# Will this change to a Trainium2 kernel pass its check?

The kernel runs 3 model parts in a row (mamba780, stable3, mt5d) on the 8 cores of one Trainium2 chip. It is written with Tile and Bass and kept as a source tree under src/, which a build step joins into one file. The check builds it, runs it in the instruction-level simulator with the race detector on, and compares the outputs with a reference. The source before the change passes.

## The change

~~~diff
--- a/src/common/arena.py
+++ b/src/common/arena.py
@@ -4,7 +4,7 @@
 KB = 1024
 BANK = 2 * KB
 LIMIT = 212_800
-SIZES = {"keys": 60 * KB, "vals": 60 * KB + 128, "proj": 37 * KB + 512, "inbox": 32_960, "fixed": 18 * KB}
+SIZES = {"keys": 60 * KB, "vals": 60 * KB + 128, "proj": 37 * KB + 512, "inbox": 25 * KB, "fixed": 20 * KB}
 REGIONS = {name: sum(list(SIZES.values())[:i]) for i, name in enumerate(SIZES)}
 assert sum(SIZES.values()) <= LIMIT
 FRAMES = {
@@ -24,6 +24,7 @@
     "stable.tail": ("keys", 48_640),
     "mt5.weights": ("keys", 0),
     "outbox": ("keys", 51_200),
+    "mt5.memory": ("keys", 53_760),
     "mt5.work": ("vals", 0),
 }
 class Frame:
--- a/src/common/banks.py
+++ b/src/common/banks.py
@@ -5,8 +5,8 @@
     "link": (1,), "val": (0,), "mix": (2,), "part": (0, 1, 5, 7), "squares": (3,), "y0": (2,),
     "turn": (6, 7, 3, 4), "s_hT": (0, 5, 1), "project": (2,), "windows": (3, 4, 7, 6), "scores": (5, 0, 1),
     "by_sequence": (3,), "spread": (0, 7, 5), "values": (4, 2), "y1_a": (1,), "y1_r": (7,), "y1_rows": (7,),
-    "gains": (5,), "memT": (5, 6), "mem_keys": (5, 6), "mem_values": (5, 6), "mem_turn": (1,), "stats": (0,),
-    "a_qkv": (1, 2, 3), "a_score": (1, 2), "a_turn": (0,), "mixed": (4, 7), "mixed_turn": (3,), "back": (3, 4),
+    "gains": (5,), "memT": (5, 6), "mem_keys": (5, 6), "mem_values": (5, 6), "mem_turn": (1,), "stats": (0, 5),
+    "a_qkv": (1, 2, 3), "a_score": (1, 2), "a_turn": (0,), "mixed": (4,), "back": (3, 4),
     "c_q": (5,), "c_score": (1, 6), "c_turn": (5, 0), "gate_up": (1, 2), "down": (2,),
 }
 
--- a/src/common/softmax.py
+++ b/src/common/softmax.py
@@ -6,12 +6,15 @@
         self.top, self.low, self.total, self.inv = (frame.tile(f"{name}_{t}", [rows, groups], F4) for t in ("top", "low", "total", "inv"))
         self.prob = frame.tile(name + "_prob", [rows, groups, n], BF)
     def peak(self, g, score):
+        self.k.nc.vector.tensor_reduce(self.top[:, g : g + 1], score, AX.X, OP.max)
+    def lower(self, g):
         one = slice(g, g + 1)
-        self.k.nc.vector.tensor_reduce(self.top[:, one], score, AX.X, OP.max)
         self.k.nc.vector.tensor_scalar(self.low[:, one], self.top[:, one], self.minus, None, OP.mult)
     def exp(self, g, score):
         one = slice(g, g + 1)
         self.k.nc.scalar.activation(self.prob[:, g, :], score, FN.Exp, bias=self.low[:, one], scale=self.scale, accum_out=self.total[:, one])
-    def invert(self):
-        self.k.nc.vector.reciprocal(self.inv[:], self.total[:])
+    def norm(self, g):
+        one = slice(g, g + 1)
+        self.k.nc.vector.reciprocal(self.inv[:, one], self.total[:, one])
+        self.k.nc.vector.tensor_scalar(self.prob[:, g, :], self.prob[:, g, :], self.inv[:, one], None, OP.mult)
 
--- a/src/main.py
+++ b/src/main.py
@@ -4,7 +4,7 @@
 ALL = ("core_a", "core_b", "hbm")
 BY_COLUMN = ("mamba780_w_z", "mamba780_w_dt", "stable3_w_q", "stable3_w_k", "stable3_w_v", "mt5d_w_gate", "mt5d_w_up")
 BY_ENTRY = ("mamba780_dt_bias", "mamba780_a_log", "mamba780_skip", "mamba780_g_o")
-BY_ROW = ("mamba780_w_o", "mt5d_mem")
+BY_ROW = ("mamba780_w_o",)
 BY_HEAD = ("stable3_k_past", "stable3_v_past")
 def input_shard_spec():
     spec = {name: (None, ALL) for name in BY_COLUMN}
--- a/src/mamba780/load.py
+++ b/src/mamba780/load.py
@@ -10,9 +10,8 @@
     act.dma_start(out=m.g_a[:], in_=ins["mamba780_g_a"].rearrange("(p j) -> p j", j=KT))
     act.dma_start(out=m.w_dt[:], in_=ins["mamba780_w_dt"].rearrange("(p j) n -> p j n", j=KT))
     state = ins["mamba780_w_u"].rearrange("(p j) n -> p j n", j=KT)[:, 0:FIRST_ROWS, WIDE:]
+    m.dt_bias, m.a_log = (row_to_all(k, m.work, n, ins["mamba780_" + n], BF, queue=act) for n in ("dt_bias", "a_log"))
     act.dma_start(out=m.w_state[0][:], in_=state)
-    m.mem = m.work.tile("mem", list(ins["mt5d_mem"].shape), BF)
-    act.dma_start(out=m.mem[:], in_=ins["mt5d_mem"][:, :])
 def load_weights(k, m):
     ins = k.ins
     wu = ins["mamba780_w_u"].rearrange("(p j) n -> p j n", j=KT)
@@ -25,13 +24,11 @@
         (m.w_o, pieces(m.w_o[:], ins["mamba780_w_o"].rearrange("(c p) n -> p c n", p=P), 1)),
     )
 def load_small(k, m):
-    act, pool, ins, w = k.nc.scalar, k.nc.gpsimd, k.ins, m.work
+    act, ins, w = k.nc.scalar, k.ins, m.work
     m.taps_own = w.tile("taps_own", [TAPS, OWN], BF)
     m.taps_state = w.tile("taps_state", [TAPS, NU * P - OWN], BF)
     act.dma_start(out=m.taps_state[:], in_=ins["mamba780_taps"][:, WIDE:])
     m.g_o = w.tile("g_o", [NCH, P], BF)
     act.dma_start(out=m.g_o[:], in_=ins["mamba780_g_o"].rearrange("(c p) -> c p", p=P))
-    m.a_log = row_to_all(k, w, "a_log", ins["mamba780_a_log"], BF)
-    m.dt_bias = row_to_all(k, w, "dt_bias", ins["mamba780_dt_bias"], BF)
-    m.skip = row_to_all(k, w, "skip", ins["mamba780_skip"], BF)
+    m.skip = row_to_all(k, w, "skip", ins["mamba780_skip"], BF, queue=act)
 
--- a/src/mt5d/attend.py
+++ b/src/mt5d/attend.py
@@ -3,7 +3,7 @@
 from src.common.softmax import Softmax
 from src.common.types import BF, F4, FN, OP, P
 from src.mt5d.config import B, HE, MEM, NK, NM, OWN_HEADS, SCALE
-from src.mt5d.norm import column, stats
+from src.mt5d.norm import HALVES, Stats
 HEADS = [slice(h * HE, (h + 1) * HE) for h in range(OWN_HEADS)]
 def project_back(k, d, name, every, w_o, x):
     nc, w = k.nc, d.work
@@ -25,70 +25,80 @@
 def mask(k, d):
     k.nc.gpsimd.memset(d.mask[:], 0.0)
     select(k.nc, d.mask[:], OP.is_ge, MASKED, 1, -1)
-def weigh_values(k, d, soft, pT, v, msg, name):
-    nc = k.nc
-    banks = [k.bank("mixed", [B, HE], F4, h) for h in range(OWN_HEADS)]
+def weigh_values(k, pT, v, msg):
+    ps = k.bank("mixed", [P, B], F4)
     for h, part in enumerate(HEADS):
-        chain(nc, banks[h][:], ((p, v[c][:, part]) for c, p in enumerate(pT[h])))
-    soft.invert()
-    mix = d.work.tile(name + "_mix", [B, P], BF)
-    for h, part in enumerate(HEADS):
-        nc.vector.tensor_scalar(mix[:, part], banks[h][:], soft.inv[:, h : h + 1], None, OP.mult)
-    back = k.bank("mixed_turn", [P, B], BF)
-    flip(k, back[:], mix[:])
-    nc.vector.tensor_copy(msg[:], back[:])
+        chain(k.nc, ps[part, :], ((v[c][:, part], p) for c, p in enumerate(pT[h])))
+    k.nc.vector.tensor_copy(msg[:], ps[:])
 def self_attend(k, d, x, msg, gap):
     nc, w = k.nc, d.work
     xg, sq = w.tile("a_xg", [P, NK, B], BF), w.tile("a_sq", [P, NK, B], BF)
-    nc.vector.tensor_tensor(xg[:], x, d.gain[:, 0:NK].unsqueeze(2).to_broadcast([P, NK, B]), OP.mult)
-    nc.scalar.activation(sq[:], x, FN.Square)
     qps, kps, vps = k.bank("a_qkv", [P, B], F4, 0), k.bank("a_qkv", [P, B], F4, 1), k.bank("a_qkv", [B, P], F4, 2)
-    rstd = stats(k, d, "a", sq)
+    row, col = Stats(k, d, "a", sq), Stats(k, d, "a_col", sq, column=True)
+    for half, part in enumerate(HALVES):
+        nc.scalar.activation(sq[:, part, :], x[:, part, :], FN.Square)
+        gain = d.gain[:, 0:NK][:, part].unsqueeze(2).to_broadcast([P, NK // 2, B])
+        nc.vector.tensor_tensor(xg[:, part, :], x[:, part, :], gain, OP.mult)
+        row.add(half)
+    rstd = row.rstd()
     chain(nc, qps[:], ((d.w_q[:, j, :], xg[:, j, :]) for j in range(NK)))
     chain(nc, kps[:], ((d.w_k[:, j, :], xg[:, j, :]) for j in range(NK)))
-    chain(nc, vps[:], ((xg[:, j, :], d.w_v[:, j, :]) for j in range(NK)))
-    rcol = column(k, d, "a", sq)
+    value = [(xg[:, j, :], d.w_v[:, j, :]) for j in range(NK)]
+    chain(nc, vps[:], value[HALVES[0]], last=False)
     qT, kT, v = w.tile("a_q", [P, B], BF), w.tile("a_k", [P, B], BF), w.tile("a_v", [B, P], BF)
     nc.vector.tensor_tensor(qT[:], qps[:], rstd[:], OP.mult)
     nc.vector.tensor_tensor(kT[:], kps[:], rstd[:], OP.mult)
     score = w.tile("a_score", [B, OWN_HEADS, B], F4)
     soft = Softmax(k, w, "a", B, OWN_HEADS, B, 1.0)
+    banks = [k.bank("a_score", [B, B], F4, h) for h in range(OWN_HEADS)]
     for h, part in enumerate(HEADS):
-        ps = k.bank("a_score", [B, B], F4, h)
-        nc.tensor.matmul(ps[:], lhsT=qT[part, :], rhs=kT[part, :], start=True, stop=True)
-        nc.vector.scalar_tensor_tensor(score[:, h, :], ps[:], SCALE, d.mask[:], OP.mult, OP.add)
+        nc.tensor.matmul(banks[h][:], lhsT=qT[part, :], rhs=kT[part, :], start=True, stop=True)
+    chain(nc, vps[:], value[HALVES[1]], first=False)
+    for half in range(2):
+        col.add(half)
+    rcol = col.rstd()
+    for h in range(OWN_HEADS):
+        nc.vector.scalar_tensor_tensor(score[:, h, :], banks[h][:], SCALE, d.mask[:], OP.mult, OP.add)
         soft.peak(h, score[:, h, :])
+        soft.lower(h)
         soft.exp(h, score[:, h, :])
     nc.vector.tensor_scalar(v[:], vps[:], rcol[:], None, OP.mult)
     gap()
     pps, pT = k.bank("a_turn", [B, OWN_HEADS, B], BF), w.tile("a_pT", [B, OWN_HEADS, B], BF)
     for h in range(OWN_HEADS):
+        soft.norm(h)
         flip(k, pps[:, h, :], soft.prob[:, h, :])
     nc.scalar.copy(pT[:], pps[:])
-    weigh_values(k, d, soft, [[pT[:, h, :]] for h in range(OWN_HEADS)], [v[:]], msg, "a")
+    weigh_values(k, [[pT[:, h, :]] for h in range(OWN_HEADS)], [v[:]], msg)
 def cross_attend(k, d, xb, sq, msg, between):
     nc, w = k.nc, d.work
-    qps = k.bank("c_q", [P, B], F4)
-    chain(nc, qps[:], ((d.w_cq[:, j, :], xb[:, j, :]) for j in range(NK)))
+    qps, col = k.bank("c_q", [P, B], F4), Stats(k, d, "c_col", sq, column=True)
+    for half, part in enumerate(HALVES):
+        chain(nc, qps[:], ((d.w_cq[:, j, :], xb[:, j, :]) for j in range(NK)[part]), first=half == 0, last=half == 1)
+        col.add(half)
     qT = w.tile("c_q", [P, B], BF)
     nc.vector.tensor_copy(qT[:], qps[:])
-    rcol = column(k, d, "c", sq)
+    rcol = col.rstd()
     plus, minus = w.tile("c_plus", [B, 1], F4), w.tile("c_minus", [B, 1], F4)
-    nc.vector.tensor_scalar(minus[:], rcol[:], -SCALE, None, OP.mult)
-    nc.vector.tensor_scalar(plus[:], rcol[:], SCALE, None, OP.mult)
     soft = Softmax(k, w, "c", B, OWN_HEADS, MEM, (plus, minus))
     for h, part in enumerate(HEADS):
         ps = k.bank("c_score", [B, MEM], F4, h)
         for at, n in ((0, 512), (512, MEM - 512)):
             nc.tensor.matmul(ps[:, at : at + n], lhsT=qT[part, :], rhs=d.kT[part, at : at + n], start=True, stop=True)
         soft.peak(h, ps[:])
+        if h == 0:
+            nc.vector.tensor_scalar(minus[:], rcol[:], -SCALE, None, OP.mult)
+            nc.vector.tensor_scalar(plus[:], rcol[:], SCALE, None, OP.mult)
+        soft.lower(h)
         soft.exp(h, ps[:])
-    between()
     pT = w.tile("c_pT", [P, OWN_HEADS, NM, B], BF)
     for h in range(OWN_HEADS):
+        soft.norm(h)
+        if h == 0:
+            between()
         pps = k.bank("c_turn", [P, NM, B], BF, h)
         for c in range(NM):
             flip(k, pps[:, c, :], soft.prob[:, h, c * P : (c + 1) * P])
-        nc.vector.tensor_copy(pT[:, h, :, :], pps[:])
-    weigh_values(k, d, soft, [[pT[:, h, c, :] for c in range(NM)] for h in range(OWN_HEADS)], [d.v[:, c, :] for c in range(NM)], msg, "c")
+        (nc.vector.tensor_copy if h else nc.scalar.copy)(pT[:, h, :, :], pps[:])
+    weigh_values(k, [[pT[:, h, c, :] for c in range(NM)] for h in range(OWN_HEADS)], [d.v[:, c, :] for c in range(NM)], msg)
 
--- a/src/mt5d/config.py
+++ b/src/mt5d/config.py
@@ -5,7 +5,6 @@
 HEAD_CORES = 6
 MEM = 640
 NM = MEM // 128
-OWN_MEM = MEM // 8
 HID = 2048
 OWN_HID = HID // 8
 NH = OWN_HID // 128
--- a/src/mt5d/ffn.py
+++ b/src/mt5d/ffn.py
@@ -2,21 +2,24 @@
 from src.common.pe import chain
 from src.common.types import BF, CORES, F4, FN, OP, P
 from src.mt5d.config import B, GELU_A, GELU_B, NH, NK
-from src.mt5d.norm import stats
+from src.mt5d.norm import HALVES, Stats
 def hidden(k, d, xb, sq, msg, between):
     nc, w = k.nc, d.work
     wide = [P, NH, B]
     xg = w.tile("f_xg", [P, NK, B], BF)
-    for part in (slice(0, 3), slice(3, NK)):
-        gain = d.gain[:, 2 * NK : 3 * NK][:, part].unsqueeze(2).to_broadcast([P, 3, B])
+    ps, stats = [k.bank("gate_up", wide, F4, i) for i in range(2)], Stats(k, d, "m", sq)
+    for t in ps:
+        nc.tensor.matmul(t[:].rearrange("p c b -> p (c b)"), lhsT=k.consts.ident[:], rhs=k.consts.zero[:, 0 : NH * B], start=True, stop=False)
+    for half, part in enumerate(HALVES):
+        gain = d.gain[:, 2 * NK : 3 * NK][:, part].unsqueeze(2).to_broadcast([P, NK // 2, B])
         nc.vector.tensor_tensor(xg[:, part, :], xb[:, part, :], gain, OP.mult)
-    ps = [k.bank("gate_up", wide, F4, i) for i in range(2)]
-    for i, wt in enumerate((d.w_gate, d.w_up)):
-        for c in range(NH):
-            chain(nc, ps[i][:, c, :], ((wt[:, j, c * P : (c + 1) * P], xg[:, j, :]) for j in range(NK)))
-        if i == 0:
-            rstd = stats(k, d, "m", sq)
+        stats.add(half)
+        if half == 1:
+            rstd = stats.rstd()
             between()
+        for i, wt in enumerate((d.w_gate, d.w_up)):
+            for c in range(NH):
+                chain(nc, ps[i][:, c, :], ((wt[:, j, c * P : (c + 1) * P], xg[:, j, :]) for j in range(NK)[part]), first=False, last=half == 1 and c == NH - 1)
     rows = rstd[:].unsqueeze(1).to_broadcast(wide)
     g, u, a, t = (w.tile("f_" + n, wide, F4) for n in "guat")
     nc.vector.tensor_tensor(g[:], ps[0][:], rows, OP.mult)
--- a/src/mt5d/memory.py
+++ b/src/mt5d/memory.py
@@ -1,21 +1,23 @@
 from src.common.pe import chain, flip
-from src.common.types import BF, CORES, F4, P
-from src.mt5d.config import NK, NM, OWN_MEM
-CUT = 6
-def share(k, mem, msg):
-    ps = k.bank("memT", [P, NK, OWN_MEM], BF)
+from src.common.types import BF, F4, P
+from src.mt5d.config import MEM, NK, NM
+BANKS = ((0, 512), (512, MEM - 512))
+def turn(k, d):
     for j in range(NK):
-        flip(k, ps[:, j, :], mem[:, j * P : (j + 1) * P])
-    k.nc.scalar.copy(msg[:], ps[:])
-def project(k, memT, w, out, bank):
-    for i, (a, b) in enumerate(((0, CUT), (CUT, CORES))):
-        ps = k.bank(bank, [P, b - a, OWN_MEM], F4, i)
-        chain(k.nc, ps[:], ((w[:, j, :], memT[:, a:b, j, :]) for j in range(NK)))
-        k.nc.vector.tensor_copy(out[:, a * OWN_MEM : b * OWN_MEM], ps[:].rearrange("p r n -> p (r n)"))
-def keys(k, d, memT):
-    project(k, memT, d.w_ck, d.kT, "mem_keys")
-def values(k, d, memT):
-    project(k, memT, d.w_cv, d.vT, "mem_values")
+        ps = k.bank("memT", [P, NM, P], BF, j)
+        for c in range(NM):
+            flip(k, ps[:, c, :], d.mem[:, c, j * P : (j + 1) * P])
+        (k.nc.vector.tensor_copy if j % 2 else k.nc.scalar.copy)(d.memT[:, j, :], ps[:].rearrange("p c n -> p (c n)"))
+def project(k, d, w, out, stage, banks=(0, 1)):
+    for i in banks:
+        at, n = BANKS[i]
+        ps = k.bank(stage, [P, n], F4, i)
+        chain(k.nc, ps[:], ((w[:, j, :], d.memT[:, j, at : at + n]) for j in range(NK)))
+        k.nc.vector.tensor_copy(out[:, at : at + n], ps[:])
+def keys(k, d, banks):
+    project(k, d, d.w_ck, d.kT, "mem_keys", banks)
+def values(k, d):
+    project(k, d, d.w_cv, d.vT, "mem_values")
     ps = k.bank("mem_turn", [P, NM, P], BF)
     for c in range(NM):
         flip(k, ps[:, c, :], d.vT[:, c * P : (c + 1) * P])
--- a/src/mt5d/norm.py
+++ b/src/mt5d/norm.py
@@ -1,17 +1,16 @@
 from src.common.norms import rsqrt_mean
 from src.common.pe import chain
-from src.common.types import F4, FN, P
+from src.common.types import F4, P
 from src.mt5d.config import B, D, EPS, NK
-def squares(k, sq, x):
-    for g in range(2):
-        part = slice(3 * g, 3 * g + 3)
-        k.nc.scalar.activation(sq[:, part, :], x[:, part, :], FN.Square)
-def stats(k, d, name, sq):
-    ps = k.bank("stats", [P, B], F4)
-    chain(k.nc, ps[:], ((k.consts.ones[:], sq[:, j, :]) for j in range(NK)))
-    return rsqrt_mean(k, d.work, name, ps[:], D, EPS)
-def column(k, d, name, sq):
-    ps = k.bank("stats", [B, 1], F4)
-    chain(k.nc, ps[:], ((sq[:, j, :], k.consts.ones[:, 0:1]) for j in range(NK)))
-    return rsqrt_mean(k, d.work, name + "_col", ps[:], D, EPS)
+HALVES = (slice(0, NK // 2), slice(NK // 2, NK))
+class Stats:
+    def __init__(self, k, d, name, sq, column=False):
+        self.k, self.d, self.name, self.sq, self.column = k, d, name, sq, column
+        self.ps = k.bank("stats", [B, 1] if column else [P, B], F4, column)
+    def add(self, half):
+        ones, blocks = self.k.consts.ones, range(NK)[HALVES[half]]
+        pairs = [(self.sq[:, j, :], ones[:, 0:1]) if self.column else (ones[:], self.sq[:, j, :]) for j in blocks]
+        chain(self.k.nc, self.ps[:], pairs, first=half == 0, last=half == 1)
+    def rstd(self):
+        return rsqrt_mean(self.k, self.d.work, self.name, self.ps[:], D, EPS)
 
--- a/src/mt5d/plan.py
+++ b/src/mt5d/plan.py
@@ -10,9 +10,11 @@
     d.w_o, d.w_co = (f.tile("d_w_" + n, [P, NK, D], BF) for n in ("o", "co"))
     d.w_gate, d.w_up = (f.tile("d_w_" + n, [P, NK, OWN_HID], BF) for n in ("gate", "up"))
     d.w_down = f.tile("d_w_down", [P, HID // P, P], BF)
-    d.tiles = {n: getattr(d, n) for n in ("w_ck", "w_cv", "w_q", "w_k", "w_v", "w_cq", "w_o", "w_co", "w_gate", "w_up", "w_down")}
+    d.mem = f.tile("d_mem", [P, NM, D], BF)
+    d.tiles = {n: getattr(d, n) for n in ("mem", "w_ck", "w_cv", "w_q", "w_k", "w_v", "w_cq", "w_o", "w_co", "w_gate", "w_up", "w_down")}
     d.kT, d.vT = (f.tile(n, [P, MEM], BF) for n in ("d_kT", "d_vT"))
     d.v = f.tile("d_v", [P, NM, P], BF)
+    d.memT = k.arena.frame("mt5.memory").tile("d_memT", [P, NK, MEM], BF)
     return d
 def plan_work(k, d):
     d.work = k.arena.frame("mt5.work")
--- a/src/schedule.py
+++ b/src/schedule.py
@@ -28,10 +28,9 @@
     "cross": ((P, dc.B), BF, False),
     "hidden": ((P, dc.NH * dc.B), BF, False),
     "y2": ((dc.B, P), BF, False),
-    "memT": ((P, dc.NK, dc.OWN_MEM), BF, False),
 }
 def run(k, stack):
-    k.x = x = Exchange(k, stack, MESSAGES, ("mix", "y0", "memT"))
+    k.x = x = Exchange(k, stack, MESSAGES, ("mix", "y0"))
     stack.enter_context(k.tc.manual_schedule(engines={ENG.PE, ENG.DVE, ENG.Activation, ENG.SP}))
     m, s = m_plan(k), s_plan.plan(k)
     switch(k, LOGS)
@@ -46,7 +45,6 @@
     s_norm.weights(k, s)
     soft.masks(k, s)
     mamba(k, m, x)
-    memory.share(k, m.mem, x.mine["memT"])
     s_plan.plan_cache(k, s)
     s_load.load_keys(k, s, 0, 8)
     s_load.load_weights(k, s, (1, 2))
@@ -113,7 +111,7 @@
         values.values(k, s, i, x.mine[f"heads{i}"])
         x.gather(f"heads{i}")
     k.stream.hold(x.ready(f"heads{i}"))
-    k.stream.load(*d_load.parts(k, d, "w_q", "w_k", "w_v", "w_ck"))
+    k.stream.load(*d_load.parts(k, d, "mem", "w_q", "w_k", "w_v", "w_ck"))
     return d
 def decoder(k, s, d, x):
     d_load.load_small(k, d)
@@ -126,29 +124,31 @@
         s_out.out_a(k, s, i, got)
     k.nc.vector.tensor_copy(x.mine["y1a"][:], s.a_ps[:])
     y1 = x.gather("y1a")
-    memT = x.gather("memT")
+    memory.turn(k, d)
     every = s_out.join(k, d.work, heads, x.cc.last_trigger)
     k.stream.hold(x.mark("y1a"))
-    k.stream.load(*d_load.parts(k, d, "w_cv", "w_o", "w_cq"))
+    k.stream.load(*d_load.parts(k, d, "w_o", "w_cv", "w_cq"))
     x0 = y1[:, 0 : dc.NK, :]
-    attend.self_attend(k, d, x0, x.mine["self"], lambda: memory.keys(k, d, memT))
+    attend.self_attend(k, d, x0, x.mine["self"], lambda: memory.keys(k, d, (1,)))
     mixed = x.gather("self")
-    k.stream.hold(x.mark("self"))
+    k.stream.hold(x.ready("self"))
     k.stream.load(*d_load.parts(k, d, "w_co"), *s_load.parts_out(k, s, 0), *d_load.parts(k, d, "w_gate", "w_up"))
-    memory.values(k, d, memT)
+    memory.keys(k, d, (0,))
+    memory.values(k, d)
     d_load.fold(k, d, 1, (d.w_cq,))
     x1, x1b, sq, keep = attend.project_back(k, d, "a", mixed, d.w_o, x0)
     attend.cross_attend(k, d, x1b, sq, x.mine["cross"], keep)
     mixed = x.gather("cross")
-    s_out.out_r(k, s, every, 0)
-    k.stream.hold(x.mark("cross"))
-    k.stream.load(*d_load.parts(k, d, "w_down"), *s_load.parts_out(k, s, 1))
+    warm(k, 8)
+    k.stream.hold(x.ready("cross"))
+    k.stream.load(*s_load.parts_out(k, s, 1), *d_load.parts(k, d, "w_down"))
     x2, x2b, sq, keep = attend.project_back(k, d, "c", mixed, d.w_co, x1)
     ffn.hidden(k, d, x2b, sq, x.mine["hidden"], lambda: switch(k, TANH))
     hid = x.gather("hidden")
     keep()
     ffn.residual(k, d, x2)
-    s_out.out_r(k, s, every, 1)
+    for half in range(2):
+        s_out.out_r(k, s, every, half)
     k.nc.scalar.copy(x.mine["y1r"][:], s.r_ps[:])
     seen = x.mark("hidden")
     s_norm.store(k, s, seen)
~~~

## Review

The diff changes SIZES and FRAMES in src/common/arena.py (REGIONS is computed from SIZES) and adds the frame mt5.memory at keys 53,760. The first question is how a frame is placed, how its end is bounded, and which other frames start near that offset.

~~~text
$ cat -n src/common/arena.py | sed -n '1,70p'
1	from math import prod
2	from src.common.banks import PLAN
3	from src.common.types import SIZE
4	KB = 1024
5	BANK = 2 * KB
6	LIMIT = 212_800
7	SIZES = {"keys": 60 * KB, "vals": 60 * KB + 128, "proj": 37 * KB + 512, "inbox": 32_960, "fixed": 18 * KB}
8	REGIONS = {name: sum(list(SIZES.values())[:i]) for i, name in enumerate(SIZES)}
9	assert sum(SIZES.values()) <= LIMIT
10	FRAMES = {
11	    "fixed": ("fixed", 0),
12	    "inbox": ("inbox", 0),
13	    "mamba.front": ("keys", 0),
14	    "mamba.back": ("vals", 0),
15	    "stable.weights": ("proj", 0),
16	    "stable.keys": ("keys", 0),
17	    "stable.early": ("vals", 53_760),
18	    "stable.spent": ("inbox", 0),
19	    "stable.scores": ("proj", 0),
20	    "stable.vals": ("vals", 0),
21	    "stable.w_oR": ("proj", 25_600),
22	    "stable.w_oA": ("proj", 12_800),
23	    "stable.probs": ("proj", 6_144),
24	    "stable.tail": ("keys", 48_640),
25	    "mt5.weights": ("keys", 0),
26	    "outbox": ("keys", 51_200),
27	    "mt5.work": ("vals", 0),
28	}
29	class Frame:
30	    def __init__(self, arena, name, skip):
31	        self.arena, self.name = arena, name
32	        region, first = FRAMES[name]
33	        self.base, self.size = REGIONS[region], SIZES[region]
34	        self.top = first + skip
35	    def tile(self, name, shape, dtype):
36	        at = self.top
37	        self.top += -(-prod(shape[1:]) * SIZE[dtype] // 32) * 32
38	        assert self.top <= self.size, f"frame {self.name}: {name} ends at {self.top} of {self.size}"
39	        return self.arena.sbuf.tile(shape, dtype, name=name, offset=self.base + at)
40	class Arena:
41	    def __init__(self, tc, stack):
42	        self.sbuf = stack.enter_context(tc.sbuf_pool(name="arena", bufs=1))
43	        self.psum = stack.enter_context(tc.psum_pool(name="banks", bufs=1))
44	    def frame(self, name, skip=0):
45	        return Frame(self, name, skip)
46	    def bank(self, stage, shape, dtype, n=0):
47	        number = PLAN[stage][n % len(PLAN[stage])]
48	        return self.psum.tile(shape, dtype, name=f"ps_{stage}", offset=number * BANK)
~~~

Frame.tile bounds a tile by its region and by nothing else (arena.py lines 35 to 39), so neighbours in keys are not checked there. Following the plan.py hunk: which tiles stand in mt5.weights, in which order, and do they stay below 51,200 and 53,760?

~~~text
$ cat -n src/mt5d/plan.py | sed -n '1,60p'
1	from src.common.types import BF, F4, P
2	from src.mt5d.config import B, D, HEAD_CORES, HID, MEM, NK, NM, OWN_HID
3	class Decoder:
4	    pass
5	def plan(k):
6	    d = Decoder()
7	    d.mine = k.pid % HEAD_CORES
8	    f = k.arena.frame("mt5.weights")
9	    d.w_ck, d.w_cv, d.w_q, d.w_k, d.w_v, d.w_cq = (f.tile("d_w_" + n, [P, NK, P], BF) for n in ("ck", "cv", "q", "k", "v", "cq"))
10	    d.w_o, d.w_co = (f.tile("d_w_" + n, [P, NK, D], BF) for n in ("o", "co"))
11	    d.w_gate, d.w_up = (f.tile("d_w_" + n, [P, NK, OWN_HID], BF) for n in ("gate", "up"))
12	    d.w_down = f.tile("d_w_down", [P, HID // P, P], BF)
13	    d.tiles = {n: getattr(d, n) for n in ("w_ck", "w_cv", "w_q", "w_k", "w_v", "w_cq", "w_o", "w_co", "w_gate", "w_up", "w_down")}
14	    d.kT, d.vT = (f.tile(n, [P, MEM], BF) for n in ("d_kT", "d_vT"))
15	    d.v = f.tile("d_v", [P, NM, P], BF)
16	    return d
17	def plan_work(k, d):
18	    d.work = k.arena.frame("mt5.work")
19	    d.mask = d.work.tile("a_mask", [B, B], F4)
~~~

From the FRAMES table in arena.py lines 10 to 28: where is each frame opened, and with which skip?

~~~text
$ grep -rnE 'frame\(|^[A-Z_, ]+ = [^{(]*$' src
src/stable3/config.py:1:B = 96
src/stable3/config.py:2:FIRST = 32
src/stable3/config.py:3:D = 2560
src/stable3/config.py:4:HEADS, OWN_HEADS, E = 32, 4, 80
src/stable3/config.py:5:OWN = OWN_HEADS * E
src/stable3/config.py:6:SCALE = 0.111803399
src/stable3/config.py:7:EPS = 1e-6
src/stable3/config.py:8:TURN = 10
src/stable3/config.py:9:NA, NB = 8, 4
src/stable3/config.py:10:START_B, START_C = 1024, 1536
src/stable3/config.py:11:SHI, SLO = 32, 4
src/stable3/config.py:12:PAIRS = B // 2
src/stable3/config.py:13:BLOCKS = 5
src/stable3/config.py:14:UNITS = 2 * SLO
src/stable3/config.py:15:PAD = 128
src/stable3/config.py:16:VHI, VLO, TWO = 16, 8, 2
src/stable3/config.py:17:G = B // TWO
src/stable3/config.py:18:COLS_A, COLS_R, START_R = 128, 192, 1024
src/stable3/config.py:19:BEYOND = 64
src/stable3/config.py:21:KEY_CHUNK, VAL_CHUNK = 12, 6
src/stable3/plan.py:4:SLOT = KEY_CHUNK * SLO * E * 2
src/stable3/plan.py:9:    proj, early = k.arena.frame("stable.weights"), k.arena.frame("stable.early")
src/stable3/plan.py:11:    s.spent = k.arena.frame("stable.spent")
src/stable3/plan.py:21:    s.val_frame = k.arena.frame("stable.vals")
src/stable3/plan.py:23:    s.keys = [k.arena.frame("stable.keys", skip=SLOT * (n - 1 - i)).tile(f"keys{i}", [P, KEY_CHUNK * SLO * E], BF) for i in range(n)]
src/stable3/plan.py:30:    s.tail = k.arena.frame("stable.tail")
src/stable3/plan.py:31:    s.s_sb = k.arena.frame("stable.scores").tile("s_sb", [P, PAIRS, UNITS * OWN_HEADS], F4)
src/stable3/plan.py:32:    f = k.arena.frame("stable.probs")
src/stable3/plan.py:34:    f = k.arena.frame("stable.w_oR")
src/stable3/plan.py:36:    s.w_oA = k.arena.frame("stable.w_oA").tile("s_w_oA", [E, HEADS, COLS_A], BF)
src/stable3/scores.py:8:BANKS = 3
src/stable3/scores.py:9:PER = PAIRS // BANKS
src/stable3/keys.py:6:PER = KEY_CHUNK // 2
src/mamba780/config.py:1:T = 128
src/mamba780/config.py:2:D = 1536
src/mamba780/config.py:3:KT = D // 128
src/mamba780/config.py:4:HEADS, HE = 48, 64
src/mamba780/config.py:5:OWN_HEADS = HEADS // 8
src/mamba780/config.py:6:OWN = OWN_HEADS * HE
src/mamba780/config.py:7:NCH = OWN // 128
(84 lines in all)
~~~

With NK and D still unread, plan.py lines 9 to 15 give no end yet, but stable.tail (keys 48,640) is open too in src/stable3/plan.py line 30. Which tiles does src/stable3/plan.py place in stable.tail, stable.keys and the inbox region?

~~~text
$ cat -n src/stable3/plan.py | sed -n '1,60p'
1	from src.common.types import BF, F4, P
2	from src.mamba780.config import T
3	from src.stable3.config import B, COLS_A, COLS_R, D, E, G, HEADS, KEY_CHUNK, NA, NB, G_PIECES, OWN, OWN_HEADS, PAD, PAIRS, SLO, START_C, TWO, UNITS, VAL_CHUNK, VLO
4	SLOT = KEY_CHUNK * SLO * E * 2
5	class Stable:
6	    pass
7	def plan(k):
8	    s = Stable()
9	    proj, early = k.arena.frame("stable.weights"), k.arena.frame("stable.early")
10	    s.work = early
11	    s.spent = k.arena.frame("stable.spent")
12	    s.turns = k.fixed
13	    s.w = [[proj.tile(f"w_{c}{b}", [P, n, OWN], BF) for b, n in (("A", NA), ("B", NB), ("C", NA))] for c in "qkv"]
14	    s.x = k.fixed.tile("s_x", [T, START_C + COLS_R], BF)
15	    s.xn = early.tile("s_xn", [T, D - 1024], BF)
16	    s.hT = k.fixed.tile("s_hT", [P, NA + NB + NA, B], BF)
17	    s.kv = k.fixed.tile("s_kv", [B, 2, OWN_HEADS, E], F4)
18	    s.q_pad = early.tile("q_pad", [B, OWN_HEADS, PAD + E + PAD], BF)
19	    return s
20	def plan_cache(k, s):
21	    s.val_frame = k.arena.frame("stable.vals")
22	    n = B // KEY_CHUNK
23	    s.keys = [k.arena.frame("stable.keys", skip=SLOT * (n - 1 - i)).tile(f"keys{i}", [P, KEY_CHUNK * SLO * E], BF) for i in range(n)]
24	    s.vals = []
25	def plan_vals(k, s, n):
26	    for i in range(len(s.vals), len(s.vals) + n):
27	        pad = 64 if i == G // VAL_CHUNK - 1 else 0
28	        s.vals.append(s.val_frame.tile(f"vals{i}", [P, VAL_CHUNK * VLO * E + pad], BF))
29	def plan_late(k, s):
30	    s.tail = k.arena.frame("stable.tail")
31	    s.s_sb = k.arena.frame("stable.scores").tile("s_sb", [P, PAIRS, UNITS * OWN_HEADS], F4)
32	    f = k.arena.frame("stable.probs")
33	    s.p = [f.tile(f"p_diag{i}", [P, TWO * OWN_HEADS, VLO, g1 - g0], BF) for i, (g0, g1) in enumerate(G_PIECES)]
34	    f = k.arena.frame("stable.w_oR")
35	    s.w_oR = [f.tile(f"s_w_oR{i}", [E, HEADS // 2, COLS_R], BF) for i in range(2)]
36	    s.w_oA = k.arena.frame("stable.w_oA").tile("s_w_oA", [E, HEADS, COLS_A], BF)
~~~

The frame list above ends after 40 lines. Where are the frames outside stable3 opened, and where are tiles placed in s.tail, s.spent, the inbox and the outbox, whose neighbours the diff moves?

~~~text
$ grep -rnE '\.frame\(|tail|spent|inbox|outbox|^(B|D|HID|NK|CORES|P) = |^B, |d\.mem\b' src
src/stable3/soft.py:5:    nc, w = k.nc, s.tail
src/stable3/soft.py:25:    nc, w = k.nc, s.tail
src/stable3/config.py:1:B = 96
src/stable3/config.py:3:D = 2560
src/stable3/values.py:5:    s.v_new = s.tail.tile("v_new", [B, OWN_HEADS, P], BF)
src/stable3/project.py:29:    nc, w = k.nc, s.spent
src/stable3/plan.py:9:    proj, early = k.arena.frame("stable.weights"), k.arena.frame("stable.early")
src/stable3/plan.py:11:    s.spent = k.arena.frame("stable.spent")
src/stable3/plan.py:21:    s.val_frame = k.arena.frame("stable.vals")
src/stable3/plan.py:23:    s.keys = [k.arena.frame("stable.keys", skip=SLOT * (n - 1 - i)).tile(f"keys{i}", [P, KEY_CHUNK * SLO * E], BF) for i in range(n)]
src/stable3/plan.py:30:    s.tail = k.arena.frame("stable.tail")
src/stable3/plan.py:31:    s.s_sb = k.arena.frame("stable.scores").tile("s_sb", [P, PAIRS, UNITS * OWN_HEADS], F4)
src/stable3/plan.py:32:    f = k.arena.frame("stable.probs")
src/stable3/plan.py:34:    f = k.arena.frame("stable.w_oR")
src/stable3/plan.py:36:    s.w_oA = k.arena.frame("stable.w_oA").tile("s_w_oA", [E, HEADS, COLS_A], BF)
src/stable3/scores.py:19:    s.q = [s.spent.tile(f"q_win{c}", [P, len(mine), OWN_HEADS, PAIRS], BF) for c, mine in enumerate(by_block())]
src/mamba780/config.py:2:D = 1536
src/mamba780/plan.py:7:    f, b = k.arena.frame("mamba.front"), k.arena.frame("mamba.back")
src/schedule.py:95:    x.open(k.arena.frame("outbox"))
src/common/kern.py:9:        self.fixed = self.arena.frame("fixed")
src/common/arena.py:7:SIZES = {"keys": 60 * KB, "vals": 60 * KB + 128, "proj": 37 * KB + 512, "inbox": 32_960, "fixed": 18 * KB}
src/common/arena.py:12:    "inbox": ("inbox", 0),
src/common/arena.py:18:    "stable.spent": ("inbox", 0),
src/common/arena.py:24:    "stable.tail": ("keys", 48_640),
src/common/arena.py:26:    "outbox": ("keys", 51_200),
src/common/exchange.py:7:        inbox = k.arena.frame("inbox")
src/common/exchange.py:10:        self.got = {n: inbox.tile("in_" + n, list(s) if trade else [s[0], CORES, *s[1:]], d) for n, (s, d, trade) in shapes.items()}
src/common/types.py:8:P = 128
src/common/types.py:9:CORES = 8
src/mt5d/config.py:1:B = 96
src/mt5d/config.py:2:D = 768
src/mt5d/config.py:3:NK = D // 128
src/mt5d/config.py:9:HID = 2048
src/mt5d/plan.py:8:    f = k.arena.frame("mt5.weights")
src/mt5d/plan.py:18:    d.work = k.arena.frame("mt5.work")
~~~

The diff removes the message memT and its gather from src/schedule.py. In which order do loads, gathers and plans stand in that file, since the decoder weights and the new d_mem land in keys?

~~~text
$ cat -n src/schedule.py | sed -n '12,91p'
12	from src.mt5d import load as d_load
13	from src.mt5d import plan as d_plan
14	from src.stable3 import config as sc
15	from src.stable3 import keys, scores, soft, values
16	from src.stable3 import load as s_load
17	from src.stable3 import norm as s_norm
18	from src.stable3 import out as s_out
19	from src.stable3 import plan as s_plan
20	from src.stable3 import project as s_project
21	MESSAGES = {
22	    "mix": ((mc.T, CORES, mc.MIX), F4, True),
23	    "y0": ((mc.T, mc.MSG), F4, False),
24	    **{f"heads{i}": ((sc.E, sc.OWN_HEADS, sc.TWO * (b - a)), BF, False) for i, (a, b) in enumerate(sc.PARTS)},
25	    "y1a": ((P, sc.B), BF, False),
26	    "y1r": ((sc.B, sc.COLS_R), BF, False),
27	    "self": ((P, dc.B), BF, False),
28	    "cross": ((P, dc.B), BF, False),
29	    "hidden": ((P, dc.NH * dc.B), BF, False),
30	    "y2": ((dc.B, P), BF, False),
31	    "memT": ((P, dc.NK, dc.OWN_MEM), BF, False),
32	}
33	def run(k, stack):
34	    k.x = x = Exchange(k, stack, MESSAGES, ("mix", "y0", "memT"))
35	    stack.enter_context(k.tc.manual_schedule(engines={ENG.PE, ENG.DVE, ENG.Activation, ENG.SP}))
36	    m, s = m_plan(k), s_plan.plan(k)
37	    switch(k, LOGS)
38	    scores.prepare(k, s)
39	    m_load.load_first(k, m)
40	    m_load.load_small(k, m)
41	    m_load.load_weights(k, m)
42	    s_load.load_weights(k, s, (0,))
43	    k.consts = Consts(k)
44	    decay.triangles(k, m)
45	    s_load.load_small(k, s)
46	    s_norm.weights(k, s)
47	    soft.masks(k, s)
48	    mamba(k, m, x)
49	    memory.share(k, m.mem, x.mine["memT"])
50	    s_plan.plan_cache(k, s)
51	    s_load.load_keys(k, s, 0, 8)
52	    s_load.load_weights(k, s, (1, 2))
53	    keys.turn(k, s, range(2))
54	    out.out(k, m, x.got["mix"], x.mine["y0"])
55	    y0 = x.gather("y0")
56	    s_plan.plan_vals(k, s, 7)
57	    s_load.load_vals(k, s, 0)
58	    keys.turn(k, s, range(2, 8))
59	    warm(k, 6)
60	    d = stable(k, s, x, y0)
61	    decoder(k, s, d, x)
62	    x.finish()
63	def mamba(k, m, x):
64	    warm(k, 8)
65	    norm.norm(k, m)
66	    project.project_dt(k, m)
67	    small.columns(k, m)
68	    decay.steps_begin(k, m)
69	    k.nc.vector.memset(m.uT[:, :, 0 : mc.TAPS - 1], 0.0)
70	    small.diagonals(k, m, (0, 1, 2))
71	    project.project_u(k, m, (0, 1, 2), k.nc.vector.tensor_copy)
72	    small.diagonals(k, m, (3, 4))
73	    decay.steps_end(k, m)
74	    project.project_u(k, m, (3, 4), k.nc.scalar.copy)
75	    conv.conv(k, m, (0, 1, 2))
76	    conv.conv(k, m, (3, 4))
77	    decay.fade(k, m)
78	    small.diagonal_skip(k, m)
79	    mix.values(k, m)
80	    mix.link(k, m)
81	    project.project_z(k, m, (0, 1, 2))
82	    conv.gate(k, m)
83	    switch(k, LOGS)
84	    mix.mix(k, m, x.mine["mix"])
85	    x.trade("mix")
86	def stable(k, s, x, y0):
87	    vec, act = k.nc.vector.tensor_copy, k.nc.scalar.copy
88	    s_norm.norm(k, s, y0)
89	    s_project.project(k, s, 0)
90	    s_norm.rows(k, s, y0)
91	    scores.begin(k, s)
~~~

Printed values settle one part: the weights with d_mem end at keys 49,408 (9,216 + 18,432 + 6,144 + 4,096 + 7,680 + 2,560 + 1,280), over stable.tail at 48,640. Open hazards: d_v over tail, outbox against d_memT, the smaller inbox with stable.spent, semaphore holds, shared banks, engine order. Which sizes does the exchange place, and how do ready and mark wait?

~~~text
$ cat -n src/common/exchange.py | sed -n '1,80p'
1	from concourse import mybir
2	from src.common.types import CORES
3	BEHIND = mybir.DependencyInfo(mybir.DependencyClass.NoSync, mybir.DependencyReason.DATA)
4	GROUP = [list(range(CORES))]
5	class Exchange:
6	    def __init__(self, k, stack, shapes, early):
7	        inbox = k.arena.frame("inbox")
8	        self.k, self.shapes, self.mine = k, shapes, {}
9	        self.open(k.fixed, early)
10	        self.got = {n: inbox.tile("in_" + n, list(s) if trade else [s[0], CORES, *s[1:]], d) for n, (s, d, trade) in shapes.items()}
11	        self.cc = stack.enter_context(k.tc.collective(replica_groups=GROUP, shared_outs=[t[:] for t in self.got.values()], sems=len(shapes) + 1))
12	        *sems, self.local = self.cc.sems
13	        self.sem = dict(zip(shapes, sems))
14	        self.sent = 0
15	    def open(self, frame, names=None):
16	        for n, (shape, dtype, _) in self.shapes.items():
17	            if n in (names or set(self.shapes) - set(self.mine)):
18	                self.mine[n] = frame.tile("out_" + n, list(shape), dtype)
19	    def _send(self, name, behind=None, **pattern):
20	        mine, got = self.mine[name], self.got[name]
21	        n = self.cc.remote_dma_broadcast_einops(got[:], mine[:], remote_sem=self.sem[name], local_sem=self.local, **pattern)
22	        if behind is not None:
23	            self.k.tc.add_manual_dep(self.cc.last_trigger.ins, behind.ins.name, BEHIND, reason="no transfer beside a more urgent one")
24	        self.sent += self.k.nc.gpsimd.remote_dma_broadcast_local_sem_inc
25	        self.cc.wait_inc(self.sem[name], n, acquire=[got[:]])
26	        return got
27	    def gather(self, name, behind=None):
28	        free = " ".join("abcd"[: len(self.mine[name].shape) - 1])
29	        return self._send(name, behind, repeat=f"R p {free} -> S p R {free}")
30	    def trade(self, name):
31	        free = " ".join("abcd"[: len(self.mine[name].shape) - 2])
32	        return self._send(name, rearrange=f"R p S {free} -> S p R {free}")
33	    def mark(self, name):
34	        return self._touch("seen_" + name, self.got[name])
35	    def ready(self, name):
36	        return self._touch("sent_" + name, self.mine[name])
37	    def _touch(self, name, tile):
38	        dims = "abcd"[: len(tile.shape) - 1]
39	        one = tile[(slice(None),) + (slice(0, 1),) * len(dims)].rearrange(f"p {' '.join(dims)} -> p ({' '.join(dims)})")
40	        spot = self.k.fixed.tile(name, [tile.shape[0], 1], tile.dtype)
41	        return self.k.nc.gpsimd.tensor_copy(spot[:], one)
42	    def finish(self):
43	        self.cc.wait_inc(self.local, self.sent, acquire_for_writing=[t[:] for t in self.mine.values()], block_collective=True)
~~~

The hunk in src/mt5d/plan.py puts mem into d.tiles and the schedule hunk loads it by d_load.parts. Which source layout and pieces does that loader give a name?

~~~text
$ cat -n src/mt5d/load.py | sed -n '1,60p'
1	from concourse import bass
2	from src.common.pe import flip
3	from src.common.stream import pieces
4	from src.common.types import BF, F4, OP, P
5	from src.mt5d.config import NK
6	def load_small(k, d):
7	    d.gains = k.fixed.tile("d_gains", [3 * NK, P], BF)
8	    for i, name in enumerate(("g_a", "g_c", "g_m")):
9	        k.nc.gpsimd.dma_start(out=d.gains[i * NK : (i + 1) * NK, :], in_=k.ins["mt5d_" + name].rearrange("(j p) -> j p", p=P))
10	def parts(k, d, *names):
11	    loads = []
12	    for name in names:
13	        tile = d.tiles[name]
14	        cols = bass.ds(d.mine * P, P) if tile.shape[2] == P else slice(None)
15	        src = k.ins["mt5d_" + name].rearrange("(j p) n -> p j n", p=P)[:, :, cols]
16	        loads.append((tile, pieces(tile[:], src, -(-1536 // tile.shape[2]))))
17	    return loads
18	def gain_columns(k, d):
19	    ps = k.bank("gains", [P, 3 * NK], BF)
20	    flip(k, ps[:], d.gains[:])
21	    d.gain = k.fixed.tile("d_gain", [P, 3 * NK], F4)
22	    k.nc.vector.tensor_copy(d.gain[:], ps[:])
23	def fold(k, d, which, tiles):
24	    for t in tiles:
25	        for j in range(NK):
26	            k.nc.vector.tensor_scalar(t[:, j, :], t[:, j, :], d.gain[:, which * NK + j : which * NK + j + 1], None, OP.mult)
~~~

The spent tiles lie in the inbox that the diff shrinks to 25,600 bytes; scores.py line 19 places q_win there. How many blocks does by_block give, and so how large are these tiles?

~~~text
$ cat -n src/stable3/scores.py | sed -n '1,60p'
1	from src.common.arena import BANK
2	from src.common.banks import PLAN
3	from src.common.pipeline import Pipeline, Step
4	from src.common.types import BF, F4, P, SIZE
5	from src.stable3.config import B, BLOCKS, E, OWN_HEADS, PAD, PAIRS, SHI, SLO, UNITS
6	from src.stable3.keys import PER as KEYS_PER
7	from src.stable3.keys import turned
8	BANKS = 3
9	PER = PAIRS // BANKS
10	def windows():
11	    return [(c, u, PAD + P * c - E * u) for c in range(BLOCKS) for u in range(UNITS) if E * u < P * (c + 1) and E * (u + 1) > P * c]
12	def prepare(k, s):
13	    k.nc.vector.memset(s.q_pad[:], 0.0)
14	def by_block():
15	    todo = windows()
16	    return [[n for n, t in enumerate(todo) if t[0] == c] for c in range(BLOCKS)]
17	def queries(k, s):
18	    nc, todo = k.nc, windows()
19	    s.q = [s.spent.tile(f"q_win{c}", [P, len(mine), OWN_HEADS, PAIRS], BF) for c, mine in enumerate(by_block())]
20	    pick = k.consts.ident[0:B, 0:B].rearrange("b (a x) -> b x a", x=2)
21	    rounds = len(PLAN["windows"])
22	    banks = [k.bank("windows", [P, 2, OWN_HEADS, PAIRS], F4, n) for n in range(rounds)]
23	    steps, pieces = [], []
24	    def step(c, part, act):
25	        ps, first = banks[len(steps) % rounds], by_block()[c][0]
26	        part_ps, out = ps[:, 0 : len(part), :, :], s.q[c][:, part[0] - first : part[-1] + 1 - first, :, :]
27	        def fill():
28	            for j, n in enumerate(part):
29	                _, u, at = todo[n]
30	                for h in range(OWN_HEADS):
31	                    last = nc.tensor.matmul(ps[:, j, h, :], lhsT=s.q_pad[:, h, at : at + P], rhs=pick[:, u // SLO, :], start=True, stop=True)
32	            return last
33	        copy = nc.scalar.copy if act else nc.vector.tensor_copy
34	        return Step(len(steps) % rounds, fill, "scalar" if act else "vector", lambda: copy(out, part_ps))
35	    for c, mine in enumerate(by_block()):
36	        for j in range(0, len(mine), 2):
37	            steps.append(step(c, mine[j : j + 2], len(steps) % 2))
38	        pieces.append((len(steps), [s.q[c]]))
39	    Pipeline(k, "window").run(steps, [s.q_pad, k.consts.ident, *banks], pieces)
40	def begin(k, s):
41	    s.score_ps = [k.bank("scores", [P, PER, UNITS * OWN_HEADS], F4, g) for g in range(BANKS)]
42	    for ps in s.score_ps:
43	        k.nc.tensor.matmul(ps[:].rearrange("p a c -> p (a c)"), lhsT=k.consts.ident[:], rhs=k.consts.zero, start=True, stop=False)
44	def scores(k, s, others, keep, other_tiles):
45	    nc, todo = k.nc, windows()
46	    others = list(others)
47	    every = -(-2 * PER * BLOCKS // len(others))
48	    issued = []
49	    def step(g):
50	        ps = s.score_ps[g]
51	        def fill():
52	            for c, mine in enumerate(by_block()):
53	                u0, n = todo[mine[0]][1], len(mine)
54	                for j in range(PER):
55	                    i = g * PER + j
56	                    last = nc.tensor.matmul(ps[:, j, u0 * OWN_HEADS : (u0 + n) * OWN_HEADS], lhsT=turned(s, i)[:, c, :],
57	                                            rhs=s.q[c][:, :, :, i], start=False, stop=j == PER - 1 and c == BLOCKS - 1)
58	                    issued.append(last)
59	                    if len(issued) % every == 0 and len(others) > 1:
60	                        others.pop(0)()
~~~

Exchange line 10 sizes got by shape, so dropping the last entry memT (8 x 6 x 80 x 2 = 7,680) leaves at most 25,280 of 25,600. q_win needs 4,608. Bank hazard: Stats(column=True) gives n=1, so bank 5, and c_q is bank 5 too, both at 5 x 2,048 by arena.py line 48. How does Tile treat overlapping tiles whose older one is still used?

~~~text
$ grep -rnE 'overlap|released|after release|stale|has been (freed|released|overwritten)' lib/concourse
(library or docs, not printed)
~~~

In the documentation pages, what happens when a pool tile at an explicit offset overlaps an older tile that is accessed again, and what is said of release or deadlock?

~~~text
$ grep -rnE 'overlap|offset=|[Dd]eadlock|release|stale' docs
(library or docs, not printed)
~~~

The lib lines did not show the rule for an older overlapping tile. The line docs/SKILL.md 167 pointed to pool.tile with an offset, and line 169 to programming-models/02-tile.md for waits and compile deadlocks. What does the Tile page say on a tile at an offset over one that is used afterwards?

~~~text
$ grep -rnE 'offset=N|offset=|same bytes|shares? bytes|older tile|earlier tile|Deadlock detected' docs/trainium-docs/programming-models/02-tile.md
(library or docs, not printed)
~~~

The Tile page says that, for tiles placed with an offset in a pool, the first write of one waits for the last use of those written earlier on its bytes. It also says that in a manual_schedule region the compile stops as a deadlock when the slot wanted by one instruction is freed only by an instruction written after it on the same engine. qps and the bank of the c_col statistics come to a wait of that kind: the copy that ends the use of qps needs a PE instruction written after the first write of that bank. What does the check of the changed kernel report?

## Verdict

1. The change gives "stats" banks (0, 5). Stats with column=True passes n=1, and arena.py lines 47-48 place it at 5 x 2,048. "c_q" stays (5,), the same offset. In cross_attend qps and c_col now share bytes.
2. Before, the c_q chain and its tensor_copy preceded column(), which used bank 0. Now the first half of c_q writes qps, col.add(0) writes c_col, and then the second half writes qps again.
3. By the rule of the Tile page for tiles placed with an offset in a pool, the first write of c_col waits for the last use of qps, which is the copy to qT. That copy needs the second half of c_q, which stands behind col.add(0) on PE; schedule.py line 35 keeps PE in written order. This is a cycle, the risk that weighs most, and it fires at the build.
4. Memory: d_v ends at keys 49,408. d_memT takes 53,760 to 61,440, exactly the end. The outbox behind 51,200 was not summed, its message sizes being partly unread. The inbox loses 7,680 bytes of the last message and keeps 25,600, enough for the remaining messages, at most 25,280. Overlapping arena tiles, such as d_v over stable.tail, get their waits from Tile.
5. Holds: ready reads the outgoing tile instead of the received one (exchange.py lines 33-41); stream.py was not read, so this stays open. The zero matmul in ffn.py and the partition halves of "mixed" stay open too, and weigh less than the cycle.

Forecast: deadlock.

## The check

~~~text
tile_stack_mamba780_stable3_mt5d.py: 42 modules, 1414 lines
E   concourse.bass_interp.DeadlockException: Deadlock detected!
E   Tile ps_stats_2644 (needed by I-2648, InstMatmult from src/common/pe.py:5) is waiting for a slot of tag 'offset=10240 bytes=2048 bufs=1 align_bytes=32' of pool 'banks' (bufs=1); all of that tag's slots are held by ps_c_q_2643.
E   If the tiles on a line above must be live at the same time, raise bufs= for their tag or give some of them another tag.
E   If tiles on the same bytes must be live at the same time, give one of them other bytes, for example with offset= or a larger ring window.
Core 0 deadlocked waiting for tile slot ps_stats_2644 (space=PSUM, bytes=262144, tag=Some("offset=10240 bytes=2048 bufs=1 align_bytes=32_banks_98")) in I-2648
(cores stuck: [0]; every core's waits and its program are in check.log)
1 failed
~~~

## Finding the cause

The check stopped at ps_stats waiting for the slot at offset 10,240 held by ps_c_q, which confirms the shared bank 5. To choose another bank for one of them, the full plan is needed: which stages stand on each bank?

~~~text
$ cat -n src/common/banks.py | sed -n '1,30p'
1	PLAN = {
2	    "warm": (4,),
3	    "hT": (0, 6, 7), "dt": (0,), "cols": (5,),
4	    "u_state": (1,), "u_val": (2,), "conv_state": (3,), "conv_val": (4,), "fade": (5, 7), "z": (6,),
5	    "link": (1,), "val": (0,), "mix": (2,), "part": (0, 1, 5, 7), "squares": (3,), "y0": (2,),
6	    "turn": (6, 7, 3, 4), "s_hT": (0, 5, 1), "project": (2,), "windows": (3, 4, 7, 6), "scores": (5, 0, 1),
7	    "by_sequence": (3,), "spread": (0, 7, 5), "values": (4, 2), "y1_a": (1,), "y1_r": (7,), "y1_rows": (7,),
8	    "gains": (5,), "memT": (5, 6), "mem_keys": (5, 6), "mem_values": (5, 6), "mem_turn": (1,), "stats": (0, 5),
9	    "a_qkv": (1, 2, 3), "a_score": (1, 2), "a_turn": (0,), "mixed": (4,), "back": (3, 4),
10	    "c_q": (5,), "c_score": (1, 6), "c_turn": (5, 0), "gate_up": (1, 2), "down": (2,),
11	}
~~~

Beside the bank plan, the order around cross_attend decides which bank is free there. Which banks and callbacks do project_back and cross_attend in the changed file use up to the c_q chain?

~~~text
$ cat -n src/mt5d/attend.py | sed -n '1,80p'
1	from src.common.consts import MASKED, select
2	from src.common.pe import chain, flip
3	from src.common.softmax import Softmax
4	from src.common.types import BF, F4, FN, OP, P
5	from src.mt5d.config import B, HE, MEM, NK, NM, OWN_HEADS, SCALE
6	from src.mt5d.norm import HALVES, Stats
7	HEADS = [slice(h * HE, (h + 1) * HE) for h in range(OWN_HEADS)]
8	def project_back(k, d, name, every, w_o, x):
9	    nc, w = k.nc, d.work
10	    out = w.tile(name + "_x", [P, NK, B], F4)
11	    low = w.tile(name + "_xb", [P, NK, B], BF)
12	    sq = w.tile(name + "_sq", [P, NK, B], BF)
13	    banks = []
14	    for g in range(2):
15	        ps = k.bank("back", [P, 3, B], F4, g)
16	        for i in range(3):
17	            c = 3 * g + i
18	            chain(nc, ps[:, i, :], ((w_o[:, r, c * P : (c + 1) * P], every[:, r, :]) for r in range(NK)))
19	        part = slice(3 * g, 3 * g + 3)
20	        nc.vector.tensor_tensor(low[:, part, :], ps[:], x[:, part, :], OP.add)
21	        nc.scalar.activation(sq[:, part, :], low[:, part, :], FN.Square)
22	        banks.append((part, ps))
23	    keep = lambda: [nc.vector.tensor_tensor(out[:, part, :], ps[:], x[:, part, :], OP.add) for part, ps in banks]
24	    return out, low, sq, keep
25	def mask(k, d):
26	    k.nc.gpsimd.memset(d.mask[:], 0.0)
27	    select(k.nc, d.mask[:], OP.is_ge, MASKED, 1, -1)
28	def weigh_values(k, pT, v, msg):
29	    ps = k.bank("mixed", [P, B], F4)
30	    for h, part in enumerate(HEADS):
31	        chain(k.nc, ps[part, :], ((v[c][:, part], p) for c, p in enumerate(pT[h])))
32	    k.nc.vector.tensor_copy(msg[:], ps[:])
33	def self_attend(k, d, x, msg, gap):
34	    nc, w = k.nc, d.work
35	    xg, sq = w.tile("a_xg", [P, NK, B], BF), w.tile("a_sq", [P, NK, B], BF)
36	    qps, kps, vps = k.bank("a_qkv", [P, B], F4, 0), k.bank("a_qkv", [P, B], F4, 1), k.bank("a_qkv", [B, P], F4, 2)
37	    row, col = Stats(k, d, "a", sq), Stats(k, d, "a_col", sq, column=True)
38	    for half, part in enumerate(HALVES):
39	        nc.scalar.activation(sq[:, part, :], x[:, part, :], FN.Square)
40	        gain = d.gain[:, 0:NK][:, part].unsqueeze(2).to_broadcast([P, NK // 2, B])
41	        nc.vector.tensor_tensor(xg[:, part, :], x[:, part, :], gain, OP.mult)
42	        row.add(half)
43	    rstd = row.rstd()
44	    chain(nc, qps[:], ((d.w_q[:, j, :], xg[:, j, :]) for j in range(NK)))
45	    chain(nc, kps[:], ((d.w_k[:, j, :], xg[:, j, :]) for j in range(NK)))
46	    value = [(xg[:, j, :], d.w_v[:, j, :]) for j in range(NK)]
47	    chain(nc, vps[:], value[HALVES[0]], last=False)
48	    qT, kT, v = w.tile("a_q", [P, B], BF), w.tile("a_k", [P, B], BF), w.tile("a_v", [B, P], BF)
49	    nc.vector.tensor_tensor(qT[:], qps[:], rstd[:], OP.mult)
50	    nc.vector.tensor_tensor(kT[:], kps[:], rstd[:], OP.mult)
51	    score = w.tile("a_score", [B, OWN_HEADS, B], F4)
52	    soft = Softmax(k, w, "a", B, OWN_HEADS, B, 1.0)
53	    banks = [k.bank("a_score", [B, B], F4, h) for h in range(OWN_HEADS)]
54	    for h, part in enumerate(HEADS):
55	        nc.tensor.matmul(banks[h][:], lhsT=qT[part, :], rhs=kT[part, :], start=True, stop=True)
56	    chain(nc, vps[:], value[HALVES[1]], first=False)
57	    for half in range(2):
58	        col.add(half)
59	    rcol = col.rstd()
60	    for h in range(OWN_HEADS):
61	        nc.vector.scalar_tensor_tensor(score[:, h, :], banks[h][:], SCALE, d.mask[:], OP.mult, OP.add)
62	        soft.peak(h, score[:, h, :])
63	        soft.lower(h)
64	        soft.exp(h, score[:, h, :])
65	    nc.vector.tensor_scalar(v[:], vps[:], rcol[:], None, OP.mult)
66	    gap()
67	    pps, pT = k.bank("a_turn", [B, OWN_HEADS, B], BF), w.tile("a_pT", [B, OWN_HEADS, B], BF)
68	    for h in range(OWN_HEADS):
69	        soft.norm(h)
70	        flip(k, pps[:, h, :], soft.prob[:, h, :])
71	    nc.scalar.copy(pT[:], pps[:])
72	    weigh_values(k, [[pT[:, h, :]] for h in range(OWN_HEADS)], [v[:]], msg)
73	def cross_attend(k, d, xb, sq, msg, between):
74	    nc, w = k.nc, d.work
75	    qps, col = k.bank("c_q", [P, B], F4), Stats(k, d, "c_col", sq, column=True)
76	    for half, part in enumerate(HALVES):
77	        chain(nc, qps[:], ((d.w_cq[:, j, :], xb[:, j, :]) for j in range(NK)[part]), first=half == 0, last=half == 1)
78	        col.add(half)
79	    qT = w.tile("c_q", [P, B], BF)
80	    nc.vector.tensor_copy(qT[:], qps[:])
~~~

A bank is only free if no other stage holds it across cross_attend. Where is each bank opened over the whole of src/, and with which index, including warm and the r_ps tile?

~~~text
$ grep -rnE 'bank\(|def keep|def warm|r_ps' src
src/stable3/soft.py:35:        ps = k.bank("spread", [P, VLO, g1 - g0], F4, i)
src/stable3/norm.py:30:    banks = [k.bank("s_hT", [P, 4, T], BF, g) for g in range(3)]
src/stable3/values.py:22:    ps = k.bank("values", [P, g1 - g0, TWO, OWN_HEADS], F4, part)
src/stable3/project.py:10:        s.proj_ps = k.bank("project", [B, OWN], F4)
src/stable3/project.py:12:def keep(k, s, i, copy):
src/stable3/scores.py:22:    banks = [k.bank("windows", [P, 2, OWN_HEADS, PAIRS], F4, n) for n in range(rounds)]
src/stable3/scores.py:41:    s.score_ps = [k.bank("scores", [P, PER, UNITS * OWN_HEADS], F4, g) for g in range(BANKS)]
src/stable3/scores.py:70:    ps = k.bank("by_sequence", [B, OWN_HEADS, BANK // SIZE[F4]], F4)
src/stable3/out.py:7:    s.a_ps = k.bank("y1_a", [COLS_A, B], F4)
src/stable3/out.py:22:        s.r_ps = k.bank("y1_r", [B, COLS_R], F4)
src/stable3/out.py:23:        nc.tensor.matmul(s.r_ps[:], lhsT=k.consts.ident[:, FIRST:], rhs=s.x[:, bass.ds((k.pid * COLS_R + START_R) % START_C, COLS_R)], start=True, stop=False)
src/stable3/out.py:24:    chain(nc, s.r_ps[:], ((every[part * half + i], s.w_oR[part][:, i, :]) for i in range(half)), first=False, last=part == 1)
src/stable3/out.py:30:        ps = k.bank("y1_rows", [B, 4, P], BF)
src/stable3/keys.py:13:    banks = [k.bank("turn", [P, BLOCKS, P], BF, n) for n in range(BANKS)]
src/mamba780/mix.py:6:    ps = k.bank("link", [P, T], F4)
src/mamba780/mix.py:11:    vt = k.bank("val", [T, NCH, P], BF)
src/mamba780/mix.py:18:    pm = k.bank("mix", [P, NCH, T], F4)
src/mamba780/mix.py:29:    banks = [k.bank("part", [T, 2, COLS], F4, g) for g in range(4)]
src/mamba780/mix.py:36:    ss = k.bank("squares", [T, 1], F4)
src/mamba780/norm.py:19:        ps = k.bank("hT", [P, 4, T], BF, g)
src/mamba780/decay.py:40:        ps = k.bank("fade", [P, 3, T], F4, g)
src/mamba780/project.py:5:    m.dt_ps = k.bank("dt", [T, OWN_HEADS], F4)
src/mamba780/project.py:8:    ps = k.bank("u_val" if 0 in blocks else "u_state", [P, len(blocks), T], F4)
src/mamba780/project.py:18:        m.z = k.bank("z", [P, NCH, T], F4)
src/mamba780/small.py:6:    ps = k.bank("cols", [P, NU * TAPS + NCH + 1], BF)
src/mamba780/conv.py:8:    ps = k.bank("conv_val" if 0 in blocks else "conv_state", [P, len(blocks), T], F4)
src/mamba780/out.py:11:    py = k.bank("y0", [T, COLS], F4)
src/schedule.py:152:    k.nc.scalar.copy(x.mine["y1r"][:], s.r_ps[:])
src/common/kern.py:10:    def bank(self, stage, shape, dtype, n=0):
src/common/kern.py:11:        return self.arena.bank(stage, shape, dtype, n)
src/common/arena.py:47:    def bank(self, stage, shape, dtype, n=0):
src/common/pe.py:7:def warm(k, n):
src/common/pe.py:8:    ps = k.bank("warm", [128, 512], F4)
src/mt5d/norm.py:9:        self.ps = k.bank("stats", [B, 1] if column else [P, B], F4, column)
src/mt5d/memory.py:7:        ps = k.bank("memT", [P, NM, P], BF, j)
src/mt5d/memory.py:14:        ps = k.bank(stage, [P, n], F4, i)
src/mt5d/memory.py:21:    ps = k.bank("mem_turn", [P, NM, P], BF)
src/mt5d/ffn.py:10:    ps, stats = [k.bank("gate_up", wide, F4, i) for i in range(2)], Stats(k, d, "m", sq)
src/mt5d/ffn.py:37:    yps = k.bank("down", [B, P], F4)
src/mt5d/attend.py:15:        ps = k.bank("back", [P, 3, B], F4, g)
(48 lines in all)
~~~

The diff of attend.py shows c_score as [B, MEM] F4, which the bank list, cut at 40 lines, does not reach. It takes 96 x 640 x 4, so 2,560 bytes per row, and covers banks 1, 2 and 6, 7. Banks 3 and 4 stay held by keep. For bank 7 as place of c_q: where do y1_rows and y1_r in src/stable3/out.py open and end?

~~~text
$ cat -n src/stable3/out.py | sed -n '1,45p'
1	from concourse import bass
2	from src.common.exchange import BEHIND
3	from src.common.pe import chain, flip
4	from src.common.types import BF, CORES, F4, P
5	from src.stable3.config import B, COLS_A, COLS_R, E, FIRST, HEADS, OWN_HEADS, PARTS, START_C, START_R, TWO
6	def begin_a(k, s):
7	    s.a_ps = k.bank("y1_a", [COLS_A, B], F4)
8	    k.nc.tensor.matmul(s.a_ps[:], lhsT=s.x[:, bass.ds(k.pid * COLS_A, COLS_A)], rhs=k.consts.ident[:, FIRST:], start=True, stop=False)
9	def out_a(k, s, part, got):
10	    b0, b1 = (TWO * g for g in PARTS[part])
11	    blocks = [got[:, r, h, :] for r in range(CORES) for h in range(OWN_HEADS)]
12	    return chain(k.nc, s.a_ps[:, b0:b1], ((s.w_oA[:, i, :], x) for i, x in enumerate(blocks)), first=False, last=part == len(PARTS) - 1)
13	def join(k, frame, gots, behind):
14	    every = frame.tile("heads_every", [E, CORES, OWN_HEADS, B], BF)
15	    for (g0, g1), got in zip(PARTS, gots):
16	        ins = k.nc.gpsimd.tensor_copy(every[:, :, :, TWO * g0 : TWO * g1], got[:])
17	        k.tc.add_manual_dep(ins.ins, behind.ins.name, BEHIND, reason="the send comes first")
18	    return [every[:, r, h, :] for r in range(CORES) for h in range(OWN_HEADS)]
19	def out_r(k, s, every, part):
20	    nc, half = k.nc, HEADS // 2
21	    if part == 0:
22	        s.r_ps = k.bank("y1_r", [B, COLS_R], F4)
23	        nc.tensor.matmul(s.r_ps[:], lhsT=k.consts.ident[:, FIRST:], rhs=s.x[:, bass.ds((k.pid * COLS_R + START_R) % START_C, COLS_R)], start=True, stop=False)
24	    chain(nc, s.r_ps[:], ((every[part * half + i], s.w_oR[part][:, i, :]) for i in range(half)), first=False, last=part == 1)
25	def rows_r(k, got):
26	    k.nc.sync.dma_start(out=k.outs[1][:, START_R:].rearrange("b (r n) -> b r n", n=COLS_R), in_=got[:])
27	def rows_a(k, frame, got):
28	    y = frame.tile("y1_rows", [B, START_R], BF)
29	    for g in range(0, CORES, 4):
30	        ps = k.bank("y1_rows", [B, 4, P], BF)
31	        for i in range(4):
32	            flip(k, ps[:, i, :], got[:, g + i, :])
33	        k.nc.scalar.copy(y[:, g * P : (g + 4) * P].rearrange("t (a b) -> t a b", b=P), ps[:])
34	    k.nc.sync.dma_start(out=k.outs[1][:, 0:START_R], in_=y[:])
~~~

The order of the callers decides whether bank 7 is idle around cross_attend. In which order do join, self_attend, cross_attend, warm and out_r stand in the changed decoder function?

~~~text
$ cat -n src/schedule.py | sed -n '110,165p'
110	    for i in range(len(sc.PARTS)):
111	        values.values(k, s, i, x.mine[f"heads{i}"])
112	        x.gather(f"heads{i}")
113	    k.stream.hold(x.ready(f"heads{i}"))
114	    k.stream.load(*d_load.parts(k, d, "mem", "w_q", "w_k", "w_v", "w_ck"))
115	    return d
116	def decoder(k, s, d, x):
117	    d_load.load_small(k, d)
118	    heads = [x.got[f"heads{i}"] for i in range(len(sc.PARTS))]
119	    d_plan.plan_work(k, d)
120	    attend.mask(k, d)
121	    d_load.gain_columns(k, d)
122	    warm(k, 14)
123	    for i, got in enumerate(heads):
124	        s_out.out_a(k, s, i, got)
125	    k.nc.vector.tensor_copy(x.mine["y1a"][:], s.a_ps[:])
126	    y1 = x.gather("y1a")
127	    memory.turn(k, d)
128	    every = s_out.join(k, d.work, heads, x.cc.last_trigger)
129	    k.stream.hold(x.mark("y1a"))
130	    k.stream.load(*d_load.parts(k, d, "w_o", "w_cv", "w_cq"))
131	    x0 = y1[:, 0 : dc.NK, :]
132	    attend.self_attend(k, d, x0, x.mine["self"], lambda: memory.keys(k, d, (1,)))
133	    mixed = x.gather("self")
134	    k.stream.hold(x.ready("self"))
135	    k.stream.load(*d_load.parts(k, d, "w_co"), *s_load.parts_out(k, s, 0), *d_load.parts(k, d, "w_gate", "w_up"))
136	    memory.keys(k, d, (0,))
137	    memory.values(k, d)
138	    d_load.fold(k, d, 1, (d.w_cq,))
139	    x1, x1b, sq, keep = attend.project_back(k, d, "a", mixed, d.w_o, x0)
140	    attend.cross_attend(k, d, x1b, sq, x.mine["cross"], keep)
141	    mixed = x.gather("cross")
142	    warm(k, 8)
143	    k.stream.hold(x.ready("cross"))
144	    k.stream.load(*s_load.parts_out(k, s, 1), *d_load.parts(k, d, "w_down"))
145	    x2, x2b, sq, keep = attend.project_back(k, d, "c", mixed, d.w_co, x1)
146	    ffn.hidden(k, d, x2b, sq, x.mine["hidden"], lambda: switch(k, TANH))
147	    hid = x.gather("hidden")
148	    keep()
149	    ffn.residual(k, d, x2)
150	    for half in range(2):
151	        s_out.out_r(k, s, every, half)
152	    k.nc.scalar.copy(x.mine["y1r"][:], s.r_ps[:])
153	    seen = x.mark("hidden")
154	    s_norm.store(k, s, seen)
155	    y1r = x.gather("y1r", behind=seen)
156	    ffn.down(k, d, hid, x.mine["y2"])
157	    y2 = x.gather("y2")
158	    s_out.rows_a(k, d.work, y1)
159	    s_out.rows_r(k, y1r)
160	    ffn.store(k, y2)
~~~

The printed order answers the question: out_r opens y1_r and rows_a opens y1_rows, both on bank 7, at schedule.py lines 151 and 158, after cross_attend at line 140; the windows and turn stages precede the decoder. Does the kernel pass with c_q moved from bank 5 to bank 7?

The message names ps_stats_2644, waiting for offset 10,240 (5 x 2,048), held by ps_c_q_2643. src/common/banks.py line 10 puts c_q on bank 5, and the changed line 8 gives stats the banks (0, 5). Line 75 of src/mt5d/attend.py opens both. Lines 76 to 78 write the first half of c_q, then col.add(0) writes the statistics, then the second half goes on with c_q. The first write of ps_stats waits for the last use of ps_c_q, which is the copy at line 80. That copy needs the second half, which stands behind col.add(0) on PE in the written order. The second bank for stats, together with the interleaving of the two chains, set this off; before, c_q was copied out before the column statistics began.

~~~diff
--- a/src/common/banks.py
+++ b/src/common/banks.py
@@ -7,6 +7,6 @@
     "by_sequence": (3,), "spread": (0, 7, 5), "values": (4, 2), "y1_a": (1,), "y1_r": (7,), "y1_rows": (7,),
     "gains": (5,), "memT": (5, 6), "mem_keys": (5, 6), "mem_values": (5, 6), "mem_turn": (1,), "stats": (0, 5),
     "a_qkv": (1, 2, 3), "a_score": (1, 2), "a_turn": (0,), "mixed": (4,), "back": (3, 4),
-    "c_q": (5,), "c_score": (1, 6), "c_turn": (5, 0), "gate_up": (1, 2), "down": (2,),
+    "c_q": (7,), "c_score": (1, 6), "c_turn": (5, 0), "gate_up": (1, 2), "down": (2,),
 }
 
~~~

The build likely gets past cross_attend: c_q on bank 7 ends at the copy to qT before the second score tile reaches that bank, and the statistics keep bank 5. The check likely passes; a later fault hidden by this stop, such as in the mixed or gate_up chains, remains possible.

~~~text
tile_stack_mamba780_stable3_mt5d.py: 42 modules, 1414 lines
Relative error of output 0 in the simulator: 4.151e-03
Relative error of output 1 in the simulator: 5.145e-03
Relative error of output 2 in the simulator: 7.862e-03
1 passed
~~~

## Why

In cross_attend (src/mt5d/attend.py, lines 75 to 78) the changed kernel writes half of the ps_c_q chain, then half of the column statistics in ps_stats, then the rest of ps_c_q. In src/common/banks.py the change gave "stats" banks (0, 5), and column=True picks bank 5, where c_q stood. The build stopped with ps_stats_2644 waiting for the slot at offset 10240 held by ps_c_q_2643, whose second half and copy to qT come later in the written order. Moving only c_q to bank 7, with the interleaving kept, passed. No run undid the interleaving alone, so its share is not isolated. In these runs the two chains failed interleaved on one bank and held interleaved on two; the source before used two banks and copied c_q out before the column statistics.

Read before the verdict: src/common/arena.py:1-70, src/mt5d/plan.py:1-60, src/stable3/plan.py:1-60, src/schedule.py:12-91, src/common/exchange.py:1-80, src/mt5d/load.py:1-60, src/stable3/scores.py:1-60.
